# Will this change to a Trainium2 kernel pass its check?

The kernel runs 3 model parts in a row (fnetb, mingru, cerebras) on the 8 cores of one Trainium2 chip. It is written with Tile and Bass and kept as a source tree under src/, which a build step joins into one file. The check builds it, runs it in the instruction-level simulator with the race detector on, and compares the outputs with a reference. The source before the change passes.

## The change

~~~diff
--- a/src/cerebras/dense.py
+++ b/src/cerebras/dense.py
@@ -29,7 +29,7 @@
 def down(core):
     c, mem, out = core, core.mem, core.bank[0][:, 0:192]
     w = c.stream.use(*(f"cd{k}" for k in range(6)))
-    wait(c.PE, *c.late.now)
+    wait(c.PE, *c.last.now)
     c.PE.matmul(out, lhsT=mem["ones"][:], rhs=mem["end_bias"][:], start=True, stop=False)
     for n, (first, last) in enumerate(PARTS):
         wait(c.PE, *c.links.hidden[n].now)
--- a/src/cerebras/heads.py
+++ b/src/cerebras/heads.py
@@ -32,7 +32,7 @@
 def value(core):
     c, mem, out = core, core.mem, ring.take(core, 4)[0:64, 0:384]
     w = c.stream.use(*(f"cv{k}" for k in range(3)))
-    wait(c.PE, *c.late.now)
+    wait(c.PE, *c.last.now)
     c.PE.matmul(out, lhsT=mem["ones"][:, 0:64], rhs=mem["v_bias"][:], start=True, stop=False)
     for k in range(12):
         ins = c.PE.matmul(out, lhsT=mem["h_t"][:, k, :], rhs=w[k // 4][:, k % 4, :], start=False, stop=k == 11)
--- a/src/common/core.py
+++ b/src/common/core.py
@@ -9,16 +9,16 @@
         nc = tc.nc
         self.PE, self.ACT, self.DVE, self.POOL, self.SP = nc.tensor, nc.scalar, nc.vector, nc.gpsimd, nc.sync
         self.pe, self.act, self.dve, self.pool = (Tick(tc, n) for n in ("pe", "act", "dve", "pool"))
-        self.first, self.early, self.small, self.late = (Tick(tc, n) for n in ("first", "early", "small", "late"))
+        self.first, self.early, self.small, self.last = (Tick(tc, n) for n in ("first", "early", "small", "last"))
         self.table = [Tick(tc, f"table{i}") for i in range(7)]
         self.mem = Arena(nc)
         self.bank = self.mem.banks
         self.columns = Columns(self)
         self.stream = Stream(self)
         self.links = Links(self)
-        self.listed = [self.pe, self.act, self.dve, self.pool, self.first, self.early, self.small, self.late]
+        self.listed = [self.pe, self.act, self.dve, self.pool, self.first, self.early, self.small, self.last]
         self.listed += self.table + self.stream.ticks
-        self.together = [self.first, self.early, self.small, self.late, *self.table]
+        self.together = [self.first, self.early, self.small, self.last, *self.table]
         self.free = {}
         self.marks = {}
         self.evacuated = [[] for _ in range(8)]
--- /dev/null
+++ b/src/common/held.py
@@ -0,0 +1,15 @@
+def held(eng, value, most):
+    reg = eng.alloc_register()
+    eng.reg_mov(reg, value)
+    return eng.snap(reg, donate=True).with_bounds(min_val=0, max_val=most)
+class Places:
+    def __init__(self, eng, rank):
+        half = rank % 2
+        self.first = {n: held(eng, half * n, n) for n in (6, 12)}
+        self.second = {n: held(eng, (1 - half) * n, n) for n in (6, 12)}
+        self.entering = held(eng, half * 24 + rank // 2, 27)
+class Late:
+    def __init__(self, eng, rank):
+        late = (rank + 6) // 8
+        self.count, self.column = held(eng, late * 16, 16), held(eng, late * 128, 128)
+
--- a/src/mingru/carry.py
+++ b/src/mingru/carry.py
@@ -2,9 +2,8 @@
 from src.common.tick import wait
 A = mybir.AluOpType
 def in_order(core, tile, width):
-    half = core.rank % 2
-    flat = tile[:].rearrange("p s c -> p (s c)")
-    return flat[:, bass.ds(half * width, width)], flat[:, bass.ds((1 - half) * width, width)]
+    flat, places = tile[:].rearrange("p s c -> p (s c)"), core.places
+    return flat[:, bass.ds(places.first[width], width)], flat[:, bass.ds(places.second[width], width)]
 def join(core, v):
     c, V, step = core, core.DVE, core.mem["step"]
     first, second = in_order(c, c.mem["last"], 12)
@@ -24,20 +23,20 @@
     c.DVE.memset(mem["joined"][:], 0.0)
     c.cleared = c.dve.by(c.DVE.memset(mem["steps_t"][:, 0, :], 0.0))
     wait(c.POOL, c.dve, v)
-    c.links.gather(c.links.ends, mem["steps_t"][:, 1, :], mem["step_t"][:], pattern="R p f -> S (R p) f")
+    c.links.gather(c.links.ends, mem["steps_t"][:, 1, :], mem["step_t"][:], False, "R p f -> S (R p) f")
     c.holds(c.pe, *c.names("step", "ident32"), bank)
     c.holds(c.dve, mem["step_t"])
     c.holds(c.pool, mem["step_t"])
 def receive(core):
     c, mem, bank = core, core.mem, core.bank[0]
-    late = (c.rank + 6) // 8
-    wait(c.DVE, c.dve, c.cleared)
-    c.DVE.wait_ge(c.links.ends.sem, late * 16)
-    steps = mem["steps_t"][:].rearrange("p s f -> p (s f)")[:, bass.ds(late * 128, 128)]
-    wait(c.PE, c.dve, c.dve.by(c.DVE.tensor_copy(mem["picked"][:], steps)))
+    wait(c.POOL, c.dve, c.cleared)
+    c.POOL.wait_ge(c.links.ends.sem, c.late.count)
+    steps = mem["steps_t"][:].rearrange("p s f -> p (s f)")[:, bass.ds(c.late.column, 128)]
+    wait(c.PE, c.pool, c.pool.by(c.POOL.tensor_copy(mem["picked"][:], steps)))
     v = c.pe.by(c.PE.transpose(bank[:, 0:96], mem["picked"][:], mem["ident32"][0:96, 0:96]))
     c.holds(c.pe, mem["picked"], mem["ident32"], bank)
-    c.holds(c.dve, mem["steps_t"], mem["picked"])
+    c.holds(c.pool, mem["steps_t"], mem["picked"])
+    c.holds(c.dve, mem["steps_t"])
     return v
 def combine(core, received):
     c, V, out, joined = core, core.DVE, core.mem["carries"], core.mem["joined"]
@@ -49,7 +48,7 @@
     wait(V, c.dve, v)
     v = c.dve.by(V.tensor_tensor_scan(out[:], joined[:, 1, :], joined[:, 0, :], 0.0, op0=A.mult, op1=A.add))
     wait(V, c.dve, v)
-    entering = out[:, bass.ds(c.rank % 2 * 24 + c.rank // 2, 6, step=4)]
+    entering = out[:, bass.ds(c.places.entering, 6, step=4)]
     first, second = in_order(c, c.mem["carry"], 6)
     ends, _ = in_order(c, c.mem["last"], 12)
     V.tensor_copy(first, entering)
--- a/src/mingru/out.py
+++ b/src/mingru/out.py
@@ -8,7 +8,7 @@
     if s == 0:
         terms.append((mem["ident"][:], lambda h: mem["keep"][:, 384 * h : 384 * h + 384], None))
         if bias:
-            terms.append((mem["ones"][:], lambda h: mem[bias][:, 384 * h : 384 * h + 384], c.late.now))
+            terms.append((mem["ones"][:], lambda h: mem[bias][:, 384 * h : 384 * h + 384], c.last.now))
     counts = sums.product(c, s, terms)
     c.holds(c.pe, mem["hidden"])
     if s == 0:
--- a/src/mingru/trail.py
+++ b/src/mingru/trail.py
@@ -1,22 +1,27 @@
 from concourse import mybir
 from src.common.tick import wait
 A = mybir.AluOpType
+POOLED = 4
 def prepare(core, sided):
-    c, mem, V = core, core.mem, core.DVE
-    wait(V, c.act, sided)
-    for f in range(6):
-        for name in ("product", "state"):
-            t = mem[name][:, f, :]
-            v = c.dve.by(V.tensor_tensor(t, t, mem["side"][:, f, :], op=A.mult))
-    c.holds(c.dve, *c.names("product", "state", "side"))
-    return v
+    c, mem, counts = core, core.mem, []
+    for eng, tick, chunks in ((c.DVE, c.dve, range(POOLED)), (c.POOL, c.pool, range(POOLED, 6))):
+        wait(eng, c.act, sided)
+        for f in chunks:
+            for name in ("product", "state"):
+                t = mem[name][:, f, :]
+                ins = eng.tensor_tensor(t, t, mem["side"][:, f, :], op=A.mult)
+        counts.append(tick.by(ins))
+        c.holds(tick, *c.names("product", "state", "side"))
+    return counts
 def trail(core, carried, prepared):
     c, mem, V = core, core.mem, core.DVE
-    wait(V, c.dve, max(carried, prepared))
+    wait(V, c.dve, max(carried, prepared[0]))
     counts = {}
     for s in (1, 0):
         at = slice(128 * s, 128 * s + 128)
         for f in range(6):
+            if f == POOLED:
+                wait(V, c.pool, prepared[1])
             ins = V.scalar_tensor_tensor(mem["hidden"][:, f, at], mem["product"][:, f, at], mem["carry"][:, s, f : f + 1], mem["state"][:, f, at], op0=A.mult, op1=A.add)
             counts[s, f] = c.dve.by(ins)
     c.holds(c.dve, *c.names("product", "state", "carry", "hidden"))
--- a/src/plan.py
+++ b/src/plan.py
@@ -19,7 +19,7 @@
     first = (("gain_row", "fnetb_g_b0"), ("bias_row", "fnetb_b_b0"), ("down_bias", "fnetb_b_m0down"))
     last = (("out_bias", "mingru_b_o"), ("v_bias", "cerebras_b_v"), ("o_bias", "cerebras_b_o"), ("end_bias", "cerebras_b_down"))
     early_rows = core.columns.loads(0) + [lambda v=v: consts.put(core, core.early, *v) for v in first]
-    small = core.columns.loads(1) + [lambda v=v: consts.put(core, core.late, *v) for v in last]
+    small = core.columns.loads(1) + [lambda v=v: consts.put(core, core.last, *v) for v in last]
     tables, up, down, gates, sides = fnetb.tables(ins), fnetb.up(ins), fnetb.down(ins), mingru.gates(ins), mingru.sides(ins)
     gated, gated_down, heads, dense = mingru.up(ins), mingru.down(ins), cerebras.heads(ins), cerebras.dense(ins)
     first, y, o = [*up, *down, *keys(0, 2), *gates[:1]], sides[:3], sides[3:]
--- a/src/schedule.py
+++ b/src/schedule.py
@@ -6,6 +6,7 @@
 from src.common.arena import BF
 from src.common.core import Core
 from src.common.flip import flip
+from src.common.held import Late, Places
 from src.common.ready import preload, spare, warm
 from src.common.tick import wait, waits
 from src.fnetb import angles, columns, config as fnetb, down, finish, tables, tokens, up
@@ -17,7 +18,7 @@
     plan.stream(c)
     c.turned, c.keys, c.pairs, c.scanned = [], Keys(c), 0, [0, 0]
     c.parts = [[c.nc.dram_tensor(f"gather{i}{n}", [256, 768], BF) for n in range(4)] for i in (0, 1)]
-    c.last = c.nc.dram_tensor("gather2", [128, 1536], BF)
+    c.third = c.nc.dram_tensor("gather2", [128, 1536], BF)
     with c.section("all layers"):
         fnet_layer(c)
         gates_part(c)
@@ -25,7 +26,7 @@
         attention(c, hand_over(c))
         dense_part(c)
     stores = [(outs[i][256 * n : 256 * n + 256, :], part[:, :]) for i, parts in enumerate(c.parts) for n, part in enumerate(parts)]
-    for some in (stores[:1], stores[1:7], stores[7:], [(outs[2][:, :], c.last[:, :])]):
+    for some in (stores[:1], stores[1:7], stores[7:], [(outs[2][:, :], c.third[:, :])]):
         store(c, some)
 def store(c, pairs):
     for arm in c.tc.SwitchCoreId([mybir.EngineType.SP], n=128):
@@ -41,7 +42,8 @@
     tables.load(c)
     c.stream.pump()
     consts.build(c)
-    c.rank = c.DVE.partition_id()
+    c.places = Places(c.DVE, c.DVE.partition_id())
+    c.late = Late(c.POOL, c.POOL.partition_id())
     warm(c, 36)
     c.links.greet(c.table[1].now)
     spare(c)
@@ -103,8 +105,10 @@
     carry.exchange(c, joined)
     c.stream.pump()
     prepared = trail.prepare(c, sided)
-    c.keys.flip("aaaaaaaaaa")
-    counts = trail.trail(c, carry.combine(c, carry.receive(c)), prepared)
+    c.keys.flip("aaaaaa")
+    received = carry.receive(c)
+    c.keys.flip("aaaa")
+    counts = trail.trail(c, carry.combine(c, received), prepared)
     warm(c, 10)
     c.stream.pump()
     product = lambda s: out.product(c, s, "go", 6, lambda f: (c.dve, counts[s, f]), "out_bias")
@@ -177,5 +181,5 @@
     dense.up(c, ready)
     c.holds(c.pool, c.parts[1][3])
     warm(c, 24)
-    last.finish(c, dense.down(c), c.last)
+    last.finish(c, dense.down(c), c.third)
 
~~~

## Review

The diff moves the picked copy in carry.receive and part of trail.prepare from DVE to POOL, and calls links.gather with a new False argument. Which lines of src/ name the tiles steps_t, step_t, picked and side, the links.ends semaphore, gather, and the attribute names late, last and rank?

~~~text
$ grep -rnE 'steps_t|step_t\b|picked|"side"|\bends\b|def gather|\.gather\(|\.late\b|\.last\b|\.rank\b|partition_id|Places|alloc_register' src
src/schedule.py:20:    c.last = c.nc.dram_tensor("gather2", [128, 1536], BF)
src/schedule.py:28:    for some in (stores[:1], stores[1:7], stores[7:], [(outs[2][:, :], c.last[:, :])]):
src/schedule.py:44:    c.rank = c.DVE.partition_id()
src/schedule.py:101:    joined = carry.join(c, scan.ends(c))
src/schedule.py:180:    last.finish(c, dense.down(c), c.last)
src/common/core.py:12:        self.first, self.early, self.small, self.late = (Tick(tc, n) for n in ("first", "early", "small", "late"))
src/common/core.py:19:        self.listed = [self.pe, self.act, self.dve, self.pool, self.first, self.early, self.small, self.late]
src/common/core.py:21:        self.together = [self.first, self.early, self.small, self.late, *self.table]
src/common/exchange.py:22:        self.ends, self.mix, self.x = (tick(n) for n in ("ends_in", "mix_in", "x_in"))
src/common/exchange.py:37:    def gather(self, arrived, theirs, mine, settle=True, pattern="R p f -> S p R f"):
src/fnetb/tables.py:5:    pids = {c.SP: c.SP.partition_id(), c.ACT: c.ACT.partition_id()}
src/plan.py:22:    small = core.columns.loads(1) + [lambda v=v: consts.put(core, core.late, *v) for v in last]
src/mingru/trail.py:10:            v = c.dve.by(V.tensor_tensor(t, t, mem["side"][:, f, :], op=A.mult))
src/mingru/trail.py:11:    c.holds(c.dve, *c.names("product", "state", "side"))
src/mingru/sides.py:16:    c, side = core, core.mem["side"]
src/mingru/plan.py:6:    "feed": ("values", LATER + 16384, (128, 4, 128), F32), "side": ("values", LATER + 18432, (128, 6, 256), BF),
src/mingru/plan.py:10:    "step_t": ("act", 35680, (12, 128), F32), "steps_t": ("act", 31584, (96, 2, 128), F32), "picked": ("act", 32608, (96, 128), F32), "opened": ("act", 3072, (128, 2, 256), BF),
src/mingru/scan.py:11:def ends(core):
src/mingru/out.py:11:            terms.append((mem["ones"][:], lambda h: mem[bias][:, 384 * h : 384 * h + 384], c.late.now))
src/mingru/carry.py:5:    half = core.rank % 2
src/mingru/carry.py:23:    v = c.dve.by(c.DVE.tensor_copy(mem["step_t"][:], bank[0:12, 0:128]))
src/mingru/carry.py:25:    c.cleared = c.dve.by(c.DVE.memset(mem["steps_t"][:, 0, :], 0.0))
src/mingru/carry.py:27:    c.links.gather(c.links.ends, mem["steps_t"][:, 1, :], mem["step_t"][:], pattern="R p f -> S (R p) f")
src/mingru/carry.py:29:    c.holds(c.dve, mem["step_t"])
src/mingru/carry.py:30:    c.holds(c.pool, mem["step_t"])
src/mingru/carry.py:33:    late = (c.rank + 6) // 8
src/mingru/carry.py:35:    c.DVE.wait_ge(c.links.ends.sem, late * 16)
src/mingru/carry.py:36:    steps = mem["steps_t"][:].rearrange("p s f -> p (s f)")[:, bass.ds(late * 128, 128)]
src/mingru/carry.py:37:    wait(c.PE, c.dve, c.dve.by(c.DVE.tensor_copy(mem["picked"][:], steps)))
src/mingru/carry.py:38:    v = c.pe.by(c.PE.transpose(bank[:, 0:96], mem["picked"][:], mem["ident32"][0:96, 0:96]))
src/mingru/carry.py:39:    c.holds(c.pe, mem["picked"], mem["ident32"], bank)
src/mingru/carry.py:40:    c.holds(c.dve, mem["steps_t"], mem["picked"])
src/mingru/carry.py:52:    entering = out[:, bass.ds(c.rank % 2 * 24 + c.rank // 2, 6, step=4)]
src/mingru/carry.py:54:    ends, _ = in_order(c, c.mem["last"], 12)
src/mingru/carry.py:56:    v = c.dve.by(V.tensor_tensor(second, entering, ends[:, 6:12], op=A.mult))
src/mingru/carry.py:58:    v = c.dve.by(V.tensor_tensor(second, second, ends[:, 0:6], op=A.add))
src/cerebras/mix.py:25:    wait(c.POOL, *c.links.ends.now)
src/cerebras/mix.py:27:    c.links.gather(c.links.mix, mem["all_mix"][:], mem["mix_t"][:])
src/cerebras/dense.py:24:        c.links.gather(c.links.hidden[n], theirs[:], mine, settle=n == 3)
src/cerebras/dense.py:32:    wait(c.PE, *c.late.now)
(42 lines in all)
~~~

The list places steps_t at act 31584 and picked at act 32608 (src/mingru/plan.py line 10), and shows gather with settle=True in src/common/exchange.py line 37, where the changed carry.exchange passes False. What does settle order there, and who increments links.ends?

~~~text
$ cat -n src/common/exchange.py | sed -n '1,70p'
1	from concourse.libnrt import PhysicalAddress
2	from concourse.replica_groups import get_dma_mask_from_physical, logical_to_physical_core_id
3	from src.common.tick import Tick, wait
4	ARMS = 128
5	def route(arm, rank):
6	    there = PhysicalAddress.from_phys(logical_to_physical_core_id(arm.logical - arm.logical % 8 + rank))
7	    return dict(pid=there.pnc, routing_id=there.rid, dma_engine_mask=get_dma_mask_from_physical(arm.pa.phys, there.phys))
8	def engines(to):
9	    return bin(to["dma_engine_mask"]).count("1")
10	def share_out(arm, rank):
11	    to, narrow = route(arm, rank), min(route(arm, r)["dma_engine_mask"] for r in range(8))
12	    if to["dma_engine_mask"] != narrow:
13	        to["dma_engine_mask"] &= ~narrow
14	    assert engines(to) == 8, to
15	    return to
16	class Links:
17	    def __init__(self, core):
18	        tick = lambda name: Tick(core.tc, name, fresh=True)
19	        self.core = core
20	        self.sent, self.lent, self.cast, self.read = (tick(n) for n in ("sent", "lent", "cast", "read"))
21	        self.pair, self.shared = ([tick(f"{n}{e}") for e in range(4)] for n in ("pair", "shared"))
22	        self.ends, self.mix, self.x = (tick(n) for n in ("ends_in", "mix_in", "x_in"))
23	        self.hidden = [tick(f"hidden_in{n}") for n in range(4)]
24	        self.rows, self.stats, self.slices = (tick(n) for n in ("rows_in", "stats_in", "slices_in"))
25	        self.calm = tick("calm")
26	        self.hello = tick("hello")
27	        self.root = [tick(f"root{i}") for i in range(3)]
28	        self.reads = dict.fromkeys(range(8), 0)
29	        self.waited = dict.fromkeys(range(8), 0)
30	    def to_pair(self, arrived, read, theirs, mine):
31	        c = self.core
32	        for arm in c.POOL.switch_core_id(n=ARMS):
33	            c.POOL.remote_dma(theirs, mine, arrived.sem, read.sem, **route(arm, arm.logical % 8 ^ 1))
34	        arrived.arrives(16)
35	        read.arrives(16)
36	        return c.pool.by(c.POOL.nop())
37	    def gather(self, arrived, theirs, mine, settle=True, pattern="R p f -> S p R f"):
38	        c, G = self.core, self.core.POOL
39	        G.remote_dma_broadcast_einops(theirs, mine, arrived.sem, self.cast.sem, repeat=pattern)
40	        self.cast.arrives(G.remote_dma_broadcast_local_sem_inc)
41	        arrived.arrives(16)
42	        if settle:
43	            wait(G, *self.cast.now)
44	        c.pool.by(G.nop())
45	    def arms(self, send, landed=None):
46	        c, after = self.core, dict(self.reads)
47	        for arm in c.POOL.switch_core_id(n=ARMS):
48	            rank = arm.logical % 8
49	            after[rank] = self.reads[rank] + send(arm, rank)
50	            if landed:
51	                if after[rank] > self.waited[rank]:
52	                    c.POOL.wait_ge(self.read.sem, after[rank])
53	                landed(rank)
54	        self.reads = after
55	        if landed:
56	            self.waited = dict(after)
57	        return c.pool.by(c.POOL.nop())
58	    def transfer(self, arm, rank, arrived, theirs, mine, by=route):
59	        to = by(arm, rank)
60	        self.core.POOL.remote_dma(theirs, mine, arrived.sem, self.read.sem, **to)
61	        return engines(to)
62	    def fan_out(self, arrived, theirs, mine, await_=()):
63	        G, transfer = self.core.POOL, self.transfer
64	        def send(arm, rank):
65	            return sum(transfer(arm, r, arrived, theirs, mine(r), share_out) for r in range(8)) if rank == 0 else 0
66	        def landed(rank):
67	            for tick in await_:
68	                G.wait_ge(tick.sem, 8)
69	        return self.arms(send, landed if await_ else None)
70	    def calm_down(self):
~~~

Settle orders the nop behind the cast semaphore (exchange.py lines 42 to 44); without it the pool count no longer says that the send has read step_t. Hazards: an overwrite of step_t, overlaps of moved tiles, POOL queue order blocking, lost waits in carry and trail, register bounds. Which tiles are declared at and around act 35680 in the file of line 10?

~~~text
$ cat -n src/mingru/plan.py | sed -n '1,40p'
1	from src.common.arena import BF, F32
2	LATER = 24576
3	TENSORS = {
4	    "state": ("values", LATER, (128, 6, 256), F32), "product": ("values", LATER + 6144, (128, 6, 256), F32),
5	    "decay": ("values", LATER + 12288, (128, 4, 128), F32), "drop": ("values", LATER + 14336, (128, 4, 128), F32),
6	    "feed": ("values", LATER + 16384, (128, 4, 128), F32), "side": ("values", LATER + 18432, (128, 6, 256), BF),
7	    "last": ("values", LATER + 22528, (128, 2, 12), F32),
8	    "step": ("values", LATER + 22624, (128, 12), F32), "carries": ("values", LATER + 23072, (128, 48), F32),
9	    "carry": ("values", LATER + 23328, (128, 2, 6), F32), "joined": ("values", LATER + 23392, (128, 2, 48), F32),
10	    "step_t": ("act", 35680, (12, 128), F32), "steps_t": ("act", 31584, (96, 2, 128), F32), "picked": ("act", 32608, (96, 128), F32), "opened": ("act", 3072, (128, 2, 256), BF),
11	    "forget_bias": ("const", 5376, (128, 12), F32), "out_bias": ("const", 3840, (1, 768), BF),
12	}
13	def pairs(ins, name):
14	    return ins[name].rearrange("(k c p) d -> k p c d", p=128, c=2)
15	def gates(ins):
16	    w = {n: pairs(ins, f"mingru_w_{n}") for n in "fu"}
17	    return [(f"g{n}{k}", w[n][k], (128, 2, 768), 2) for k in range(3) for n in "fu"]
18	def sides(ins):
19	    return [(f"g{n}{k}", pairs(ins, f"mingru_w_{n}")[k], (128, 2, 768), 2) for n in "yo" for k in range(3)]
20	def up(ins):
21	    w = {n: ins[f"mingru_w_m{m}"].rearrange("(k c p) d -> k p c d", p=128, c=3) for n, m in (("mg", "gate"), ("mu", "up"))}
22	    return [(f"{n}{k}", w[n][k], (128, 3, 1024), 4) for k in range(2) for n in ("mg", "mu")]
23	def down(ins):
24	    return [(f"md{k}", pairs(ins, "mingru_w_mdown")[k], (128, 2, 768), 2) for k in range(4)]
~~~

That file puts step_t in act from byte 35680, 128 float32 columns of 512 bytes, so up to 36192, on partitions 0 to 11. Which other lines of src/ place something in the act region, so that an overlap with step_t, steps_t or picked can be decided, and where is the region laid out?

~~~text
$ grep -rnE '\("act", |"act"|'"'"'act'"'"'|"step_t"|def holds|def place|mem\.at\(|"spare|ACT_|act=' src
src/common/arena.py:3:REGION = {"const": (0, 7168), "keys": (7168, 49152), "values": (56320, 49152), "ring": (105472, 67584), "act": (173056, 39744)}
src/common/arena.py:11:    def place(self, name, region, offset, shape, dtype=BF):
src/common/core.py:11:        self.pe, self.act, self.dve, self.pool = (Tick(tc, n) for n in ("pe", "act", "dve", "pool"))
src/common/core.py:29:    def holds(self, tick, *tensors):
src/common/shared.py:3:    "xt0": ("act", 0, (128, 2, 6, 128), BF), "xt1": ("act", 3072, (128, 2, 6, 128), BF), "hidden": ("act", 6144, (128, 12, 256), BF),
src/common/shared.py:4:    "send": ("act", 12288, (128, 768), BF), "rows": ("act", 13824, (128, 768), BF), "keep": ("act", 15360, (128, 768), BF),
src/common/shared.py:5:    **{f"recv{e}": ("act", 16896 + 1536 * e, (128, 768), BF) for e in range(4)},
src/common/shared.py:6:    "stat": ("act", 39424, (128, 8), F32), "raw": ("act", 39456, (128, 12), F32), "spare": ("act", 39520, (128, 8), F32),
src/common/shared.py:7:    "square_sums": ("act", 39552, (128, 2), F32), "diag": ("act", 13824, (128, 128), BF),
src/common/ready.py:7:    core.dve.by(core.DVE.memset(core.mem["spare"][:], 0.0))
src/common/ready.py:8:    core.holds(core.dve, core.mem["spare"])
src/common/ready.py:10:    c, spare = core, core.mem["spare"]
src/fnetb/plan.py:7:    "wide": ("values", LATER + 9216, (128, 768), F32), "gain_row": ("act", 23040, (1, 768), BF), "bias_row": ("act", 24576, (1, 768), BF),
src/plan.py:9:def place(core):
src/mingru/plan.py:10:    "step_t": ("act", 35680, (12, 128), F32), "steps_t": ("act", 31584, (96, 2, 128), F32), "picked": ("act", 32608, (96, 128), F32), "opened": ("act", 3072, (128, 2, 256), BF),
src/mingru/carry.py:23:    v = c.dve.by(c.DVE.tensor_copy(mem["step_t"][:], bank[0:12, 0:128]))
src/mingru/carry.py:27:    c.links.gather(c.links.ends, mem["steps_t"][:, 1, :], mem["step_t"][:], pattern="R p f -> S (R p) f")
src/mingru/carry.py:29:    c.holds(c.dve, mem["step_t"])
src/mingru/carry.py:30:    c.holds(c.pool, mem["step_t"])
src/cerebras/plan.py:6:    "row_in": ("act", 16896, (64, 768), BF), "rows_in": ("act", 23040, (64, 768), BF), "stat_in": ("act", 39584, (64, 8), F32),
src/cerebras/plan.py:7:    "all_mix": ("act", 26112, (128, 8, 192), BF),
src/cerebras/plan.py:8:    "all_x": ("act", 18432, (128, 8, 102), F32), "x_sent": ("act", 29600, (128, 102), F32), "h_t": ("act", 3072, (128, 12, 64), BF), "q_t": ("act", 4608, (128, 192), BF),
src/cerebras/plan.py:9:    "k_t": ("act", 4992, (128, 192), BF), "qk": ("act", 5376, (128, 192), F32), "new_v": ("act", 36608, (64, 384), BF),
src/cerebras/plan.py:10:    "spread": ("act", 37376, (64, 3, 64), BF), "scores": ("act", 0, (128, 192), F32), "weights": ("act", 768, (64, 384), BF),
src/cerebras/plan.py:11:    "fourfold": ("act", 23040, (64, 3, 4, 128), BF), "weights_t": ("act", 34656, (128, 4, 192), BF), "mix_t": ("act", 36192, (128, 192), BF),
src/cerebras/plan.py:12:    "x_own": ("act", 37760, (128, 192), F32), "end_bias": ("act", 30368, (1, 192), BF),
src/cerebras/plan.py:13:    "x_slice": ("act", 30752, (128, 192), BF), "peak": ("act", 31136, (64, 16), F32), "y_own": ("act", 31200, (128, 192), BF),
src/cerebras/plan.py:14:    "wide_rows": ("act", 31584, (128, 1536), BF), "h2_t": ("act", 0, (128, 12, 128), BF), "hidden3": ("act", 3072, (128, 6, 128), BF),
src/cerebras/plan.py:15:    "all_hidden0": ("act", 6144, (128, 8, 128), BF), "all_hidden1": ("act", 8192, (128, 8, 256), BF),
src/cerebras/plan.py:16:    "all_hidden2": ("act", 12288, (128, 8, 256), BF), "all_hidden3": ("act", 16384, (128, 8, 128), BF),
src/build.py:181:    def place(name):
~~~

cerebras/plan.py line 11 puts weights_t at act 34656 with 4*192*2 = 1536 bytes, ending at 36192, so it covers step_t's bytes 35680 to 36192; wide_rows ends at 34656 and mix_t starts at 36192. Which engine writes weights_t, and behind which waits, in src/cerebras/weights.py?

~~~text
$ cat -n src/cerebras/weights.py | sed -n '1,60p'
1	from concourse import mybir
2	from src.common import softmax
3	from src.common.tick import wait
4	from src.cerebras.config import SCALE
5	A = mybir.AluOpType
6	COPY = mybir.ActivationFunctionType.Copy
7	def rows(core, scored, new):
8	    c, mem, peak = core, core.mem, core.mem["peak"]
9	    wait(c.PE, c.dve, scored)
10	    for i in range(3):
11	        lhsT = mem["scores"][:].rearrange("p (b h) -> p h b", h=3)[:, i]
12	        ins = c.PE.transpose(c.bank[3][0:64, 128 * i : 128 * i + 128], lhsT, mem["ident32"][:])
13	    v = c.pe.by(ins)
14	    ready = [(c.pe, v), (c.pe, new)]
15	    r = softmax.exponentials(c, c.bank[3][0:64, 0:384], c.bank[2][0:64, 0:3], mem["weights"], peak, ready, SCALE)
16	    wait(c.DVE, c.dve, r)
17	    wait(c.ACT, c.dve, r)
18	    out, source = mem["fourfold"], mem["weights"][:].rearrange("p (i s n) -> p i s n", i=3, s=4)
19	    for i in range(3):
20	        to = out[:, i].rearrange("p s (f n) -> p s f n", f=4)
21	        inp = source[:, i].unsqueeze(2).broadcast_to([64, 4, 4, 32])
22	        if i == 2:
23	            a = c.act.by(c.ACT.activation(to, inp, COPY, scale=peak[:, 6 + i : 7 + i]))
24	        else:
25	            d = c.dve.by(c.DVE.tensor_scalar(to, inp, peak[:, 6 + i : 7 + i], None, op0=A.mult))
26	    w = c.dve.by(c.DVE.tensor_tensor(peak[:, 12:15], peak[:, 9:12], peak[:, 6:9], op=A.mult))
27	    wait(c.DVE, c.dve, w)
28	    for i in range(3):
29	        s = c.dve.by(c.DVE.tensor_scalar(mem["spread"][:, i, :], mem["ident"][0:64, 0:64], peak[:, 12 + i : 13 + i], None, op0=A.mult))
30	    c.holds(c.pe, *c.names("scores", "ident32"), c.bank[3])
31	    c.holds(c.act, mem["weights"], peak, out, c.bank[3])
32	    c.holds(c.dve, mem["weights"], peak, out, *c.names("spread", "ident"), c.bank[2], c.bank[3])
33	    return d, a, s
34	def columns(core, d, a):
35	    c, mem, counts = core, core.mem, []
36	    wait(c.PE, c.dve, d)
37	    wait(c.PE, c.act, a)
38	    mask = mem["quarter"][:].unsqueeze(1).broadcast_to([128, 2, 192])
39	    for half, bank in enumerate((c.bank[0], c.bank[3])):
40	        for s in (0, 1):
41	            for i in range(3):
42	                to = bank[:, 192 * s : 192 * s + 192].rearrange("p (b h) -> p h b", h=3)[:, i]
43	                ins = c.PE.matmul(to, lhsT=mem["fourfold"][:, i, 2 * half + s, :], rhs=mem["ident"][0:64, 0:64], start=True, stop=True)
44	        wait(c.DVE, c.pe, c.pe.by(ins))
45	        out = mem["weights_t"][:, 2 * half : 2 * half + 2, :]
46	        counts.append(c.dve.by(c.DVE.tensor_tensor(out, bank[:, 0:384].rearrange("p (s f) -> p s f", s=2), mask, op=A.mult)))
47	    c.holds(c.pe, *c.names("fourfold", "ident"), c.bank[0], c.bank[3])
48	    c.holds(c.dve, *c.names("weights_t", "quarter"), c.bank[0], c.bank[3])
49	    return counts
~~~

DVE writes weights_t in weights.py lines 45 and 46 after waits on PE, DVE and ACT counts (lines 36, 37, 44), none on cast there. Which lines of src/ wait on the cast semaphore or use links or waits, so that something between carry.exchange and weights.py line 46 might still order the read of step_t? The name cast comes from exchange.py.

~~~text
$ grep -rnE 'cast\.|\.cast\b|links\.|calm|waits\(|settle|c\.holds\(c\.pool' src
src/schedule.py:36:    v = c.links.to_root(i, lambda r: c.parts[i][r // 2][128 * (r % 2) : 128 * (r % 2) + 128, :], c.mem["keep"][:])
src/schedule.py:38:    c.holds(c.pool, c.mem["keep"], *c.parts[i])
src/schedule.py:46:    c.links.greet(c.table[1].now)
src/schedule.py:134:    c.links.fan_out(c.links.rows, c.mem["row_in"][:], lambda r: of(keep[:], r))
src/schedule.py:138:    v = c.links.fan_out(c.links.stats, c.mem["stat_in"][:, 0:4], lambda r: of(stat, r), (c.links.rows, c.links.stats))
src/schedule.py:139:    c.sliced = c.links.fan_out(c.links.slices, c.mem["x_slice"][:], lambda r: keep[:, 192 * (r % 4) : 192 * (r % 4) + 192], (c.links.slices,))
src/schedule.py:140:    c.holds(c.pool, *c.names("keep", "row_in", "x_slice", "stat", "stat_in"))
src/schedule.py:162:    waits(c.PE, {tick.name: (tick, n) for tick, n in c.stream.placed}.values())
src/schedule.py:168:    c.holds(c.pool, c.parts[0][0])
src/schedule.py:171:    c.holds(c.pool, *c.parts[0][1:], *c.parts[1][:3])
src/schedule.py:172:    c.links.calm_down()
src/schedule.py:178:    c.holds(c.pool, c.parts[1][3])
src/common/sums.py:24:        wait(eng, *c.links.sent.now)
src/common/sums.py:28:    c.links.to_pair(c.links.pair[e], c.links.sent, into[:], out[:])
src/common/sums.py:29:    c.holds(c.pool, into, out)
src/common/sums.py:32:    wait(c.PE, *c.links.pair[e].now)
src/common/sums.py:42:    c.links.to_pair(c.links.shared[e], c.links.lent, xt[:, 1], xt[:, 0])
src/common/sums.py:43:    c.holds(c.pool, xt)
src/common/sums.py:44:    return [ready, [c.links.shared[e].now]]
src/common/flip.py:13:    waits(c.PE, ready)
src/common/flip.py:21:        wait(eng, *c.links.lent.now)
src/common/stream.py:66:            waits(c.SP, free)
src/common/stream.py:86:        waits(self.core.PE, last.values())
src/common/tick.py:19:def waits(eng, pairs):
src/common/ring.py:3:    waits(core.PE, core.evacuated[i])
src/common/exchange.py:20:        self.sent, self.lent, self.cast, self.read = (tick(n) for n in ("sent", "lent", "cast", "read"))
src/common/exchange.py:25:        self.calm = tick("calm")
src/common/exchange.py:37:    def gather(self, arrived, theirs, mine, settle=True, pattern="R p f -> S p R f"):
src/common/exchange.py:39:        G.remote_dma_broadcast_einops(theirs, mine, arrived.sem, self.cast.sem, repeat=pattern)
src/common/exchange.py:40:        self.cast.arrives(G.remote_dma_broadcast_local_sem_inc)
src/common/exchange.py:42:        if settle:
src/common/exchange.py:43:            wait(G, *self.cast.now)
src/common/exchange.py:70:    def calm_down(self):
src/common/exchange.py:71:        self.arms(lambda arm, rank: 0, lambda rank: self.core.POOL.nop().then_inc(self.calm.sem, 1) if rank else None)
src/common/exchange.py:85:                c.POOL.nop().then_inc(self.calm.sem, 1)
src/common/exchange.py:87:        c.marks["calm"] = (self.calm, self.calm.arrives(1))
src/common/exchange.py:89:        c.holds(c.pool, t)
src/fnetb/columns.py:6:    waits(c.PE, ready)
src/fnetb/up.py:13:        waits(c.PE, ready[slot])
src/plan.py:28:    rows += [*keys(10, 16), *later(8, 13), *heads, *later(13, 16), *dense[:-4], ("calm",), *dense[-4:]]
(61 lines in all)
~~~

The lines shown name cast only in exchange.py, where line 43 is its wait, but 21 of 61 lines stayed unprinted. Which lines in src/cerebras use links, POOL or the pool count, so that a later gather that settles before weights.py line 46 would be seen, with what DVE waits for after it?

~~~text
$ grep -rnE 'links\.|POOL|c\.pool|wait\(c\.DVE|wait\(V' src/cerebras
src/cerebras/mix.py:17:    wait(c.DVE, c.pe, c.pe.by(ins))
src/cerebras/mix.py:24:    waits(c.POOL, [c.links.sent.now, c.links.lent.now])
src/cerebras/mix.py:25:    wait(c.POOL, *c.links.ends.now)
src/cerebras/mix.py:26:    wait(c.POOL, c.dve, mixed)
src/cerebras/mix.py:27:    c.links.gather(c.links.mix, mem["all_mix"][:], mem["mix_t"][:])
src/cerebras/mix.py:28:    c.holds(c.pool, mem["mix_t"], mem["all_mix"])
src/cerebras/intake.py:8:        wait(eng, c.pool, arrived)
src/cerebras/widen.py:9:        wait(eng, *c.links.x.now)
src/cerebras/widen.py:12:    wait(c.DVE, c.dve, v)
src/cerebras/dense.py:21:        wait(c.POOL, c.act, c.act.by(ins))
src/cerebras/dense.py:24:        c.links.gather(c.links.hidden[n], theirs[:], mine, settle=n == 3)
src/cerebras/dense.py:25:        c.holds(c.pool, mem["hidden3"], theirs)
src/cerebras/dense.py:35:        wait(c.PE, *c.links.hidden[n].now)
src/cerebras/finish.py:6:    wait(c.DVE, c.pe, summed)
src/cerebras/finish.py:8:    wait(c.POOL, c.dve, v)
src/cerebras/finish.py:9:    c.links.to_root(2, lambda r: gather[:, 192 * r : 192 * r + 192], mem["y_own"][:])
src/cerebras/finish.py:11:    c.holds(c.pool, mem["y_own"], gather)
src/cerebras/weights.py:16:    wait(c.DVE, c.dve, r)
src/cerebras/weights.py:27:    wait(c.DVE, c.dve, w)
src/cerebras/weights.py:44:        wait(c.DVE, c.pe, c.pe.by(ins))
src/cerebras/scores.py:13:    wait(c.DVE, c.pe, c.pe.by(ins))
src/cerebras/scores.py:20:    wait(c.DVE, c.act, q)
src/cerebras/scores.py:21:    wait(c.DVE, c.dve, k)
src/cerebras/prepare.py:6:    wait(V, c.dve, v)
src/cerebras/heads.py:21:    wait(c.DVE, c.pe, counts["k"])
src/cerebras/out.py:7:    wait(c.PE, c.pool, c.sliced)
src/cerebras/out.py:11:    wait(c.PE, *c.links.mix.now)
src/cerebras/out.py:23:    wait(c.DVE, c.pe, summed)
src/cerebras/out.py:27:    wait(c.POOL, c.dve, v)
src/cerebras/out.py:28:    c.links.gather(c.links.x, mem["all_x"][:], x[:])
src/cerebras/out.py:30:    c.holds(c.pool, x, mem["all_x"])
~~~

In src/cerebras the gathers stand at mix.py 27, out.py 28 and dense.py 24; mix and x carry the default settle, and whether any precedes the DVE write of weights_t depends on the stage order. Does lib/ order a send's read behind later sends of the same queue? The names come from exchange.py lines 39 and 40.

~~~text
$ grep -rnE 'def remote_dma_broadcast|remote_dma_broadcast_local_sem_inc|local_sem.*(read|source|sent)|same (queue|ring).*order|queue.*(FIFO|in order)|happens.before' lib/concourse
(library or docs, not printed)
~~~

The gather in carry.exchange comes before the trail and the attention part in the diff's schedule.py. Which stages run between the exchange and the DVE write of weights_t? The hunks of src/schedule.py around lines 95 to 180 lead here.

~~~text
$ cat -n src/schedule.py | sed -n '94,168p'
94	    send_rows(c, 0)
95	    c.holds(c.dve, mem["keep"])
96	    c.holds(c.act, mem["keep"])
97	    preload(c, F.Sigmoid)
98	    gates.forget_and_feed(c, mem["xt1"], 0, ready[0])
99	    begun = sides.begin(c, mem["xt1"])
100	    gates.forget_and_feed(c, mem["xt1"], 1, ready[1])
101	    joined = carry.join(c, scan.ends(c))
102	    sided = sides.end(c, mem["xt1"], begun)
103	    carry.exchange(c, joined)
104	    c.stream.pump()
105	    prepared = trail.prepare(c, sided)
106	    c.keys.flip("aaaaaaaaaa")
107	    counts = trail.trail(c, carry.combine(c, carry.receive(c)), prepared)
108	    warm(c, 10)
109	    c.stream.pump()
110	    product = lambda s: out.product(c, s, "go", 6, lambda f: (c.dve, counts[s, f]), "out_bias")
111	    sums.send(c, 2, product(1))
112	    product(0)
113	def gated_part(c):
114	    mem = c.mem
115	    c.keys.flip("adadadada")
116	    summed = sums.receive(c, 2)
117	    c.stream.pump()
118	    wait(c.ACT, *c.rows_sent)
119	    ready = turn_over(c, 2, summed, mingru.EPS, False, mem["xt0"], mingru.MLP_GAIN, keep=mem["keep"], idle=24)
120	    counts = gated.up(c, mem["xt0"], ready)
121	    c.stream.pump()
122	    product = lambda s: out.product(c, s, "md", 8, lambda f: (c.dve, counts[f // 2, s]))
123	    sums.send(c, 3, product(1))
124	    product(0)
125	    c.keys.flip("adadad")
126	def hand_over(c):
127	    summed = sums.receive(c, 3)
128	    a, d = sums.copy(c, 0, c.mem["keep"], [n for _, n in summed])
129	    wait(c.POOL, c.act, a)
130	    wait(c.POOL, c.dve, d)
131	    keep = c.mem["keep"]
132	    c.stream.pump()
133	    of = lambda t, r: t[64 * (r % 2) : 64 * (r % 2) + 64]
134	    c.links.fan_out(c.links.rows, c.mem["row_in"][:], lambda r: of(keep[:], r))
135	    counted = norm.stats(c, [keep[:, 0:384], keep[:, 384:768]], cerebras.EPS, True, [(c.act, a), (c.dve, d)])
136	    wait(c.POOL, c.dve, counted)
137	    stat = c.mem["stat"][:, 0:4]
138	    v = c.links.fan_out(c.links.stats, c.mem["stat_in"][:, 0:4], lambda r: of(stat, r), (c.links.rows, c.links.stats))
139	    c.sliced = c.links.fan_out(c.links.slices, c.mem["x_slice"][:], lambda r: keep[:, 192 * (r % 4) : 192 * (r % 4) + 192], (c.links.slices,))
140	    c.holds(c.pool, *c.names("keep", "row_in", "x_slice", "stat", "stat_in"))
141	    c.holds(c.dve, keep)
142	    return v
143	def attention(c, arrived):
144	    mem = c.mem
145	    send_rows(c, 1)
146	    c.stream.pump()
147	    c.keys.flip("aaaaaaadadad")
148	    assert c.keys.n == BANKS
149	    c.stream.pump()
150	    normalized = intake.normalize(c, arrived)
151	    warm(c, 24)
152	    ready = intake.flip(c, normalized)
153	    warm(c, 12)
154	    q, k = heads.query_and_key(c, ready)
155	    preload(c, F.Exp)
156	    multiplied = scores.multiply(c, q, k)
157	    scored = scores.cached(c, c.keys, q)
158	    new = scores.new(c, multiplied)
159	    c.stream.pump()
160	    d, a, spread = weights.rows(c, scored, new)
161	    v = heads.value(c)
162	    waits(c.PE, {tick.name: (tick, n) for tick, n in c.stream.placed}.values())
163	    ready = weights.columns(c, d, a)
164	    mix.new(c, spread, v)
165	    mixed = mix.cached(c, ready)
166	    preload(c, F.Gelu_apprx_tanh)
167	    mix.exchange(c, mixed)
168	    c.holds(c.pool, c.parts[0][0])
~~~

The library search pointed to lib/concourse/open_sends.py line 2 and to tile.py lines 738 to 743. schedule.py lines 103 to 163 place weights.columns after the exchange, with no other gather printed between. What must precede an overwrite of an open send's source?

~~~text
$ cat -n lib/concourse/open_sends.py | sed -n '1,80p'
(library or docs, not printed)
~~~

That file concerns resets of descriptor rings, not overwrites of a source, so its lines 1 to 80 did not show the answer. Open stays the read of step_t by the unsettled send against weights.py line 46. What do the docs say of the race detector and of a DMA's source read: does only its own semaphore order it, or later completions too?

~~~text
$ grep -rnE '[Rr]ace detect|local_sem|[Oo]verwrit.*source|source.*(overwrit|reuse)|completion.*order|out of order|remote_dma' docs
(library or docs, not printed)
~~~

The docs pointed to 05-dma-engines.md line 97 for completion order and line 425, by which a completed descriptor shows that an earlier descriptor has finished its read, though not its write, provided both ran on the same SDMA engine and in the same queue of it. If that condition held, the later sends of to_pair counted on sent could cover step_t's read. Does the section at line 97 extend that to sends on another queue or set of engines, and to the detector?

~~~text
$ cat -n docs/trainium-docs/engines/05-dma-engines.md | sed -n '95,150p'
(library or docs, not printed)
~~~

The section gave hardware ring order per SDMA engine, and its lines did not settle whether the detector credits a later send with an earlier send's read. Closed by lines: register bounds, renamed names, POOL waiting on ends. Still open: sent and cross-core covers for step_t, and queue order in POOL. What does the check report on the overlap of step_t and weights_t?

## Verdict

1. The picked copy in carry.receive and two chunks of trail.prepare move to POOL, rank values go to held registers, late is renamed last, and the gather in carry.exchange now passes settle=False.
2. Before, exchange.py lines 42 and 43 held POOL until cast showed the send had read step_t; the nop on line 44 then carried that in the pool count. Now the nop follows the issue alone.
3. step_t is act 35680 to 36192 (mingru/plan.py line 10: 128 float32 columns, partitions 0 to 11). weights_t is 34656 + 4*192*2 = 36192 (cerebras/plan.py line 11), so its last 512 bytes cover step_t.
4. DVE writes weights_t at weights.py line 46, after waits on PE, ACT and DVE counts. The gather in mix.py line 27, whose settle would cover both sends, comes later (schedule.py lines 163 and 167).
5. Cores of rank 0 and 1 wait for (rank + 6)//8*16 = 0 on ends in receive; the static ends wait, mix.py line 25, also follows the write. On these ranks the read of step_t and the write likely have no order.
6. Bounds fit: 24 + 3 = 27. picked ends at 32608 + 512 = 33120, clear of step_t. POOL's wait for the scan is likely covered by carry.exchange's wait on DVE.
7. Open: whether later sends' sent counts or cross-core waits are credited with the read. Weighed as likely not, the result is a data race.

Forecast: data race.

## The check

~~~text
tile_stack_fnetb_mingru_cerebras.py: 51 modules, 1703 lines
E   concourse.bass_interp.WorkerRaceCondition: Worker process crashed during simulation: 1 (exit code 1), 2 (exit code 1), 3 (exit code 1), 4 (exit code 1), 5 (exit code 1), 6 (exit code 1), 7 (exit code 1), 8 (exit code 1)
E   Worker 1 raised bass_rust.RaceCondition: Single-core race (core 0)
E   WRITE(timed_kernel/weights_t_166) without proper synchronization with prior op READ(timed_kernel/step_t_139) that updates cast to 16, but this WRITE only waited on cast >= 0. The prior op reads the source of core 0's remote-DMA group 6: 8 of 8 directions arrived; core 0 semaphore 134: arrival value 4, this WRITE is ordered after 0; core 6 semaphore 134: arrival value 16, this WRITE is ordered after 0; core 2 semaphore 134: arrival value 16, this WRITE is ordered after 0; core 5 semaphore 134: arrival value 16, this WRITE is ordered after 0; core 3 semaphore 134: arrival value 16, this WRITE is ordered after 0; core 4 semaphore 134: arrival value 16, this WRITE is ordered after 0; core 7 semaphore 134: arrival value 16, this WRITE is ordered after 0; core 1 semaphore 134: arrival value 16, this WRITE is ordered after 0 (semaphore values counted in increments since the start of the program).
E   Prior Instruction I-3489 :  PL RemoteDMABroadcastHostgenTriggerAnt wait:S[dve]>=84 out=[dt.float32@timed_kernel/steps_t_140_set+128:[[256, 96], [1, 128]]] in=[dt.float32@timed_kernel/step_t_139_set:[[128, 12], [1, 128]]] contiguous_bytes=512 remote_sem=134 remote_sem_name=ends_in local_sem_update=SyncUpdate(sync_type='semaphore', id=124, ant_name='cast', update_mode='sem-add-imm', update_value=16, update_reg=None) src_stride_d=0 src_stride_i=262144 src_stride_j=0 dst_stride_s=3145728 dst_stride_i=262144 dst_stride_j=0 dim_i=12 dim_j=1 dst_shared=False cce=0 cce_dtype=0 replica_group_size=8 port_peer_only=False  layer=timed_kernel
E   Current Instruction I-7372 : DVE TensorTensor wait:S[pe]>=130 out=[dt.bfloat16@timed_kernel/weights_t_166_set+384:[[768, 128], [1, 384]]] in=[dt.float32@bank3_set:[[512, 128], [1, 384]], dt.bfloat16@timed_kernel/quarter_148_set:[[192, 128], [0, 2], [1, 192]]] op=AluOpType.mult  update:S[dve]++1 layer=timed_kernel
E   Prior READ AP: PhysicalAccessPattern(ap=[[128, 12], [1, 128]], offset=0, dtype=dt.float32, dynamic_ap_info=None, memref='timed_kernel/step_t_139', memsetref='timed_kernel/step_t_139_set', shape_register=None, bass_ap=None)
E   Current WRITE AP: PhysicalAccessPattern(ap=[[768, 128], [1, 384]], offset=384, dtype=dt.bfloat16, dynamic_ap_info=None, memref='timed_kernel/weights_t_166', memsetref='timed_kernel/weights_t_166_set', shape_register=None, bass_ap=None)
E   Shadow view of prior READ:729
E   Shadow view of current WRITE:1804
E   Prior Instruction Traceback:
E     File "test_sim_stack_fnetb_mingru_cerebras.py", line 1161, in test_tile_stack_fnetb_mingru_cerebras
E       _rtest()
E     File "test_sim_stack_fnetb_mingru_cerebras.py", line 867, in test_tile_stack_fnetb_mingru_cerebras
E       _ret = tile_stack_fnetb_mingru_cerebras_kernel(tc, ins, outs)
E     File "src/main.py:17, in tile_stack_fnetb_mingru_cerebras_kernel
E       schedule__run(tc, ins, outs)
E     File "src/schedule.py:24, in schedule__run
E       schedule__gates_part(c)
E     File "src/schedule.py:105, in schedule__gates_part
E       mingru_carry__exchange(c, joined)
E     File "src/mingru/carry.py:26, in mingru_carry__exchange
E       c.links.gather(c.links.ends, mem["steps_t"][:, 1, :], mem["step_t"][:], False, "R p f -> S (R p) f")
E     File "src/common/exchange.py:39, in gather
E       G.remote_dma_broadcast_einops(theirs, mine, arrived.sem, self.cast.sem, repeat=pattern)
E     File "concourse/bass.py", line 830, in remote_dma_broadcast_einops
E   Current Instruction Traceback:
E     File "test_sim_stack_fnetb_mingru_cerebras.py", line 1161, in test_tile_stack_fnetb_mingru_cerebras
E       _rtest()
E     File "test_sim_stack_fnetb_mingru_cerebras.py", line 867, in test_tile_stack_fnetb_mingru_cerebras
E       _ret = tile_stack_fnetb_mingru_cerebras_kernel(tc, ins, outs)
E     File "src/main.py:17, in tile_stack_fnetb_mingru_cerebras_kernel
E       schedule__run(tc, ins, outs)
E     File "src/schedule.py:26, in schedule__run
E       schedule__attention(c, schedule__hand_over(c))
E     File "src/schedule.py:167, in schedule__attention
E       ready = cerebras_weights__columns(c, d, a)
E     File "src/cerebras/weights.py:46, in cerebras_weights__columns
E       counts.append(c.dve.by(c.DVE.tensor_tensor(out, bank[:, 0:384].rearrange("p (s f) -> p s f", s=2), mask, op=cerebras_weights__A.mult)))
E   caused by RuntimeError: in instruction I-7372: OpDebugInfo(OpDebugInfoData { op_name: None, tensorizer_id: None, filename: Some("tile_stack_fnetb_mingru_cerebras.py"), lineno: Some(1008), bass_funcname: Some("cerebras_weights__columns"), kernel_name: Some("test_tile_stack_fnetb_mingru_cerebras:timed_kernel"), 
E   (The other workers' errors are in this exception's `raised`, and on stderr.)
1 failed
~~~

## Finding the cause

The check answered with a RaceCondition on core 0: DVE's write of weights_t (weights.py line 46) is not ordered after the read of step_t, with cast waited only to 0. Do the other workers' errors in check.log name the same pair, or another?

~~~text
$ grep -rnE 'without proper synchronization|raced|Race\(|raised bass_rust' check.log
542:E   Worker 1 raised bass_rust.RaceCondition: Single-core race (core 0)
543:E   WRITE(timed_kernel/weights_t_166) without proper synchronization with prior op READ(timed_kernel/step_t_139) that updates cast to 16, but this WRITE only waited on cast >= 0. The prior op reads the source of core 0's remote-DMA group 6: 8 of 8 directions arrived; core 0 semaphore 134: arrival value 4, this WRIT
~~~

A likely cure is a wait on the cast count by DVE ahead of weights.py line 46, in place of POOL's stop in exchange.py. How do wait and the now attribute of Tick work in src/common/tick.py, so that cast.now there means the count of the first gather? The file is imported in weights.py line 3.

~~~text
$ grep -rnE . src/common/tick.py
1:class Tick:
2:    def __init__(self, tc, name, fresh=False):
3:        self.sem = tc.alloc_semaphore(name, fresh=fresh)
4:        self.name, self.n, self.base, self.seen = name, 0, 0, {}
5:    def by(self, ins, k=1):
6:        ins.then_inc(self.sem, k)
7:        self.n += k
8:        return self.n
9:    def arrives(self, k):
10:        self.n += k
11:        return self.n
12:    @property
13:    def now(self):
14:        return self, self.n
15:def wait(eng, tick, value):
16:    if value > max(tick.base, tick.seen.get(id(eng), 0)):
17:        eng.wait_ge(tick.sem, value - tick.base)
18:        tick.seen[id(eng)] = value
19:def waits(eng, pairs):
20:    for tick, value in pairs:
21:        wait(eng, tick, value)
~~~

The write stands in weights.columns, called from schedule.py line 163 of the source before the change. How does carry.py stand now, with the moved copy on POOL and the tile holds, so that the order of the sends and of the pool count in the changed kernel can be read?

~~~text
$ cat -n src/mingru/carry.py | sed -n '1,62p'
1	from concourse import bass, mybir
2	from src.common.tick import wait
3	A = mybir.AluOpType
4	def in_order(core, tile, width):
5	    flat, places = tile[:].rearrange("p s c -> p (s c)"), core.places
6	    return flat[:, bass.ds(places.first[width], width)], flat[:, bass.ds(places.second[width], width)]
7	def join(core, v):
8	    c, V, step = core, core.DVE, core.mem["step"]
9	    first, second = in_order(c, c.mem["last"], 12)
10	    two = lambda ap: ap.rearrange("p (k f) -> p k f", k=2)
11	    wait(V, c.dve, v)
12	    v = c.dve.by(V.tensor_tensor(two(step[:]), two(first), second[:, 6:12].unsqueeze(1).broadcast_to([128, 2, 6]), op=A.mult))
13	    wait(V, c.dve, v)
14	    v = c.dve.by(V.tensor_tensor(step[:, 0:6], step[:, 0:6], second[:, 0:6], op=A.add))
15	    c.holds(c.dve, step, c.mem["last"])
16	    return v
17	def exchange(core, v):
18	    c, mem, bank = core, core.mem, core.bank[0]
19	    wait(c.PE, c.dve, v)
20	    w = c.pe.by(c.PE.transpose(bank[0:12, 0:128], mem["step"][:], mem["ident32"][:]))
21	    wait(c.DVE, c.pe, w)
22	    v = c.dve.by(c.DVE.tensor_copy(mem["step_t"][:], bank[0:12, 0:128]))
23	    c.DVE.memset(mem["joined"][:], 0.0)
24	    c.cleared = c.dve.by(c.DVE.memset(mem["steps_t"][:, 0, :], 0.0))
25	    wait(c.POOL, c.dve, v)
26	    c.links.gather(c.links.ends, mem["steps_t"][:, 1, :], mem["step_t"][:], False, "R p f -> S (R p) f")
27	    c.holds(c.pe, *c.names("step", "ident32"), bank)
28	    c.holds(c.dve, mem["step_t"])
29	    c.holds(c.pool, mem["step_t"])
30	def receive(core):
31	    c, mem, bank = core, core.mem, core.bank[0]
32	    wait(c.POOL, c.dve, c.cleared)
33	    c.POOL.wait_ge(c.links.ends.sem, c.late.count)
34	    steps = mem["steps_t"][:].rearrange("p s f -> p (s f)")[:, bass.ds(c.late.column, 128)]
35	    wait(c.PE, c.pool, c.pool.by(c.POOL.tensor_copy(mem["picked"][:], steps)))
36	    v = c.pe.by(c.PE.transpose(bank[:, 0:96], mem["picked"][:], mem["ident32"][0:96, 0:96]))
37	    c.holds(c.pe, mem["picked"], mem["ident32"], bank)
38	    c.holds(c.pool, mem["steps_t"], mem["picked"])
39	    c.holds(c.dve, mem["steps_t"])
40	    return v
41	def combine(core, received):
42	    c, V, out, joined = core, core.DVE, core.mem["carries"], core.mem["joined"]
43	    steps = c.bank[0][:, 0:72].rearrange("p (g h k) -> p h k g", g=3, h=2)
44	    wait(V, c.pe, received)
45	    for k in (0, 1):
46	        to = joined[:, k, :].rearrange("p (h f g) -> p h f g", h=2, g=4)[:, :, :, 1:4]
47	        v = c.dve.by(V.tensor_copy(to, steps[:, :, 6 * k : 6 * k + 6]))
48	    wait(V, c.dve, v)
49	    v = c.dve.by(V.tensor_tensor_scan(out[:], joined[:, 1, :], joined[:, 0, :], 0.0, op0=A.mult, op1=A.add))
50	    wait(V, c.dve, v)
51	    entering = out[:, bass.ds(c.places.entering, 6, step=4)]
52	    first, second = in_order(c, c.mem["carry"], 6)
53	    ends, _ = in_order(c, c.mem["last"], 12)
54	    V.tensor_copy(first, entering)
55	    v = c.dve.by(V.tensor_tensor(second, entering, ends[:, 6:12], op=A.mult))
56	    wait(V, c.dve, v)
57	    v = c.dve.by(V.tensor_tensor(second, second, ends[:, 0:6], op=A.add))
58	    c.holds(c.dve, out, joined, *c.names("carry", "last"), c.bank[0])
59	    return v
~~~

The lines found in check.log name the same pair, weights_t over step_t with cast waited to 0, for core 0; no other worker's error is printed. Tick.now gives the count traced so far (tick.py lines 12 to 14). Does a DVE wait on cast.now ahead of weights.py line 46 remove the race and leave POOL unstopped?

The message names DVE's write of weights_t (weights.py line 46) against the read of step_t by the broadcast at exchange.py line 39, which counts 16 on cast; the write had waited for cast >= 0. The tiles share act bytes 35680 to 36192. The set-off is the False passed to gather at carry.py line 26: exchange.py lines 42 and 43 no longer stop POOL for cast, so the nop on line 44 raises the pool count at once and DVE's later pool waits say nothing of the send's read. Arrivals on ends do not help either: the message shows this write ordered after value 0 on each core's semaphore 134. The missing wait belongs where step_t's bytes are overwritten; the next cast increment comes from the gather in mix.py, traced later.

~~~diff
--- a/src/cerebras/weights.py
+++ b/src/cerebras/weights.py
@@ -35,6 +35,7 @@
     c, mem, counts = core, core.mem, []
     wait(c.PE, c.dve, d)
     wait(c.PE, c.act, a)
+    wait(c.DVE, *c.links.cast.now)
     mask = mem["quarter"][:].unsqueeze(1).broadcast_to([128, 2, 192])
     for half, bank in enumerate((c.bank[0], c.bank[3])):
         for s in (0, 1):
~~~

The race between weights_t and step_t should be gone, because DVE now waits for cast to reach 16 before line 46 writes. POOL stays unstopped after the first gather. The check likely passes; a hazard that the crash hid, likely in the chunks moved to POOL, is the remaining doubt.

~~~text
tile_stack_fnetb_mingru_cerebras.py: 51 modules, 1704 lines
Relative error of output 0 in the simulator: 3.646e-03
Relative error of output 1 in the simulator: 6.453e-03
Relative error of output 2 in the simulator: 7.492e-03
1 passed
~~~

## Why

carry.exchange passes False for settle, so gather in src/common/exchange.py skips POOL's wait on cast, and the nop that raises the pool count follows the send without it. The broadcast reads step_t, act bytes 35680 to 36192; weights_t, 1536 bytes from 34656, covers those bytes, and DVE writes it at src/cerebras/weights.py line 46. The check printed a RaceCondition for this pair on core 0, the write having waited only for cast >= 0. One added line, DVE's wait on cast.now in weights.columns, made the check pass with False kept.

In these runs the overwrite of step_t's bytes raced when no wait for the send's cast count stood between send and overwrite, and held when one did, on POOL before the change or on DVE after the patch.

Read before the verdict: src/common/exchange.py:1-70, src/mingru/plan.py:1-40, src/cerebras/weights.py:1-60, src/schedule.py:94-168, lib/concourse/open_sends.py:1-80, docs/trainium-docs/engines/05-dma-engines.md:95-150.
